# Will this change to a Trainium2 kernel pass its check?

The kernel runs 3 model parts in a row (swinl, vae, smol135) on the 8 cores of one Trainium2 chip. It is written with Tile and Bass and kept as a source tree under src/, which a build step joins into one file. The check builds it, runs it in the instruction-level simulator with the race detector on, and compares the outputs with a reference. The source before the change passes.

## The change

~~~diff
--- a/src/schedule.py
+++ b/src/schedule.py
@@ -47,7 +47,6 @@
     v_qkv.keys_values(k)
     v_qkv.tail_queries(k)
     tail.part(k)
-    tail.combine(k)
 def smol(k):
     m_qkv.run(k)
     cache.pad_scores(k)
@@ -75,15 +74,16 @@
     consts.build_group_mean(k, v_config.CH // v_config.GROUPS, v_config.ROWS / v_config.N)
     consts.build_edge(k, k.nc.inline_tensor(EDGES, name="edges"))
     tail.key_mask(k)
-def prepare_rest(k, stream):
+def loads_ahead(k, stream):
     stream.run(v_plan.loads(k))
+    for i in range(2):
+        stream.run(m_plan.key_load(k, i))
+    m_plan.COLS.blank(k)
+    stream.run(m_plan.weight_loads(k))
+    stream.run(m_plan.value_loads(k))
     v_plan.COLS.turn(k)
     conv.bias(k)
-    for i in range(2):
-        stream.run(m_plan.key_load(k, i))
-    stream.run(m_plan.value_loads(k))
-    m_plan.COLS.blank(k)
-    stream.run(m_plan.weight_loads(k))
+def cache_ahead(k, stream):
     m_plan.COLS.turn(k)
     cache.rotations(k)
     cache.blanks(k)
@@ -100,11 +100,17 @@
         stream = Stream(k)
         prepare(k, stream)
         swinl(k, stream)
-        prepare_rest(k, stream)
-        vae(k)
-        s_store.run(k)
-        smol(k)
-        v_qkv.own_queries(k)
-        own.spread(k)
-        own.run(k)
+        loads_ahead(k, stream)
+        with tc.manual_schedule(engines={ENG.Pool}):
+            vae(k)
+            s_store.turn(k)
+            s_store.send(k)
+            own.spread(k)
+            tail.combine(k)
+            cache_ahead(k, stream)
+            smol(k)
+            s_store.store(k)
+            v_qkv.own_queries(k)
+            own.run(k)
+            own.store(k)
 
--- a/src/smol/plan.py
+++ b/src/smol/plan.py
@@ -24,7 +24,7 @@
         sb("m_k1", [PARTS, TILES, DH], "s_mlp", "v_conv2"),
         sb("m_kT", [PARTS, pairs, PAIRS * 128], "s_mlp", "m_attn"),
         sb("m_knew", [PARTS, pairs], "v_gn1", "m_attn"),
-        sb("m_v", [PARTS, pairs, TILES, DH], "s_mlp", "m_attn"),
+        sb("m_v", [PARTS, pairs, TILES, DH], "v_gn1", "m_attn"),
         sb("m_rot", [DH, 2, DH], "v_gn1", "m_in"),
         sb("m_sel", [TOK, SEQ], "v_gn1", "m_in"),
         sb("m_stack", [PARTS, 32], "v_gn1", "m_attn"),
@@ -86,5 +86,5 @@
 def key_load(k, i):
     return [Load(f"m_k{i % 2}", [(k.sb(f"m_k{i % 2}")[:], _cache(k, "k")[:, i])])]
 def value_loads(k):
-    return [Load("m_v", [(k.sb("m_v")[:, i], _cache(k, "v")[:, i])]) for i in range(SEQ * KV)]
+    return [Load("m_v", [(k.sb("m_v")[:, i], _cache(k, "v")[:, i]) for i in range(SEQ * KV)])]
 
--- a/src/swinl/config.py
+++ b/src/swinl/config.py
@@ -7,6 +7,7 @@
 QK_ROWS = CG + 2 * PER
 KT = CH // 128
 HT = HID // 128
+PIECE = 6
 ROW_TILES = ((0, 128), (128, 128), (256, 64))
 SPLIT = PER * WIN // 2
 OWN = WIN // 2
--- a/src/swinl/mlp.py
+++ b/src/swinl/mlp.py
@@ -1,6 +1,6 @@
 from src.common.base import FN
 from src.common.norms import shift
-from src.swinl.config import HT, KT, OWN, TILE
+from src.swinl.config import HT, KT, OWN, PIECE, TILE
 from src.swinl.plan import COLS
 STEP, RING = 3, 4
 STEPS = HT // STEP
@@ -10,7 +10,7 @@
         m = s * STEP + n
         out = acc[:, n * OWN : (n + 1) * OWN]
         for t in range(KT):
-            left = k.sb("s_wup")[:, t, m * 128 : (m + 1) * 128]
+            left = k.sb(f"s_wup{m // PIECE}")[:, t, m % PIECE * 128 : (m % PIECE + 1) * 128]
             nc.tensor.matmul(out, lhsT=left, rhs=k.sb("s_h2")[:, t, :], start=t == 0, stop=t == KT - 1)
     for n in range(STEP):
         m = s * STEP + n
@@ -21,7 +21,7 @@
 def _down(k, s):
     for m in range(s * STEP, (s + 1) * STEP):
         for o in range(KT):
-            left = k.sb("s_wdown")[:, m, o * 128 : (o + 1) * 128]
+            left = k.sb(f"s_wdown{m // PIECE}")[:, m % PIECE, o * 128 : (o + 1) * 128]
             fresh = m == 0 and o % 3 == 0
             k.nc.tensor.matmul(_out(k, o), lhsT=left, rhs=k.sb("s_hid")[:, m, :], start=fresh, stop=m == HT - 1, skip_group_check=True)
 def _residual(k):
--- a/src/swinl/norm.py
+++ b/src/swinl/norm.py
@@ -4,12 +4,13 @@
 from src.swinl.plan import COLS
 def run(k):
     nc = k.nc
-    x, xn, mv, eye = k.sb("s_x"), k.sb("s_xn"), k.sb("s_mv"), k.sb("eye")
+    xn, mv, eye = k.sb("s_xn"), k.sb("s_mv"), k.sb("eye")
     turn = k.ps("s_turn0"), k.ps("s_turn1")
     for i, (r0, rn) in enumerate(ROW_TILES):
-        row_stats(k, x[:rn, i, :], k.sb("s_stats")[:rn, i], mv[:rn, i, 0:2], 384)
+        x = k.sb(f"s_x{i}")[:rn]
+        row_stats(k, x, k.sb("s_stats")[:rn, i], mv[:rn, i, 0:2], 384)
         inv_sqrt_log(k, mv[:rn, i, 2:3], mv[:rn, i, 1:2], EPS)
-        centre_scale(nc.vector, xn[:rn, i, :], x[:rn, i, :], mv[:rn, i, 0:1], mv[:rn, i, 2:3])
+        centre_scale(nc.vector, xn[:rn, i, :], x, mv[:rn, i, 0:1], mv[:rn, i, 2:3])
         for c in range(KT):
             nc.tensor.transpose(turn[c // 3][:, c % 3, r0 : r0 + rn], xn[:rn, i, c * 128 : (c + 1) * 128], eye[:rn, :rn])
     for c in range(KT):
--- a/src/swinl/plan.py
+++ b/src/swinl/plan.py
@@ -3,7 +3,7 @@
 from src.common.base import BF, F32, PARTS
 from src.common.stream import Load
 from src.common.vectors import Columns
-from src.swinl.config import CG, CH, CM, GROUPS, HANKEL, HANKEL_FIRST, HID, HT, KT, OWN, PER, QK_ROWS, ROW_TILES, TILE, WIN
+from src.swinl.config import CG, CH, CM, GROUPS, HANKEL, HANKEL_FIRST, HID, HT, KT, OWN, PER, PIECE, QK_ROWS, ROW_TILES, TILE, WIN
 COLS = Columns(
     "s",
     [("swinl_g_a", 128), ("swinl_b_a", 128), ("swinl_g_m", 128), ("swinl_b_m", 128), ("swinl_b_up", 128), ("swinl_b_down", 128)]
@@ -18,19 +18,19 @@
     tiles = len(ROW_TILES)
     out = COLS.plan("s_begin", "s_mlp")
     out += [
-        sb("s_x", [PARTS, tiles, CH], "s_norm", "s_norm"),
+        *[sb(f"s_x{i}", [PARTS, CH], "s_begin", "s_norm") for i in range(tiles)],
         sb("s_xn", [PARTS, tiles, CH], "s_norm", "s_norm"),
         sb("s_stats", [PARTS, tiles, 2, 6], "s_norm", "s_norm", F32),
         sb("s_mv", [PARTS, tiles, 3], "s_norm", "s_norm", F32),
         sb("s_hT", [PARTS, KT, WIN], "s_norm", "s_norm"),
-        sb("s_wqkv", [PARTS, 3, KT, CM], "s_norm", "s_norm"),
+        *[sb(f"s_w{n}", [PARTS, KT, CM], "s_begin", "s_norm") for n in "qkv"],
         sb("s_bqs", [CG, GROUPS], "s_norm", "s_norm", F32),
         sb("s_bv", [PARTS, CM], "s_norm", "s_norm"),
         sb("s_pick", [2 * PER, PER], "s_norm", "s_norm"),
         sb("s_q", [QK_ROWS, GROUPS, WIN], "s_norm", "s_attn"),
         sb("s_k", [QK_ROWS, GROUPS, PER, WIN], "s_norm", "s_attn"),
         sb("s_v", [PARTS, tiles, CM], "s_norm", "s_attn"),
-        sb("s_hankel", [PARTS, GROUPS * PER, HANKEL], "s_norm", "s_attn"),
+        *[sb(f"s_hankel{g}", [PARTS, PER, HANKEL], "s_begin", "s_attn") for g in range(GROUPS)],
         sb("s_sum", [PARTS, WIN], "s_norm", "s_attn"),
         sb("s_max", [PARTS, 3, PER], "s_norm", "s_attn", F32),
         sb("s_parts", [PARTS, 3, 2 * PER], "s_norm", "s_attn"),
@@ -39,16 +39,16 @@
         sb("s_mine", [CG, GROUPS, OWN], "s_attn", "s_swap"),
         sb("s_theirs0", [CG, GROUPS - 1, OWN], "s_norm", "s_swap"),
         sb("s_theirs1", [CG, 1, OWN], "s_norm", "s_swap"),
-        sb("s_wo", [CG, 2 * GROUPS, CH], "s_norm", "s_swap"),
-        sb("s_own", [TILE, 2, CH], "s_norm", "s_swap"),
+        *[sb(f"s_wo{i}", [CG, GROUPS, CH], "s_begin", "s_swap") for i in range(2)],
+        *[sb(f"s_own{i}", [TILE, CH], "s_begin", "s_swap") for i in range(2)],
         sb("s_bo", [1, CH], "s_norm", "s_swap"),
         sb("s_midb", [TILE, 2, CH], "s_swap", "s_mlp"),
         sb("s_midn", [TILE, 2, CH], "s_swap", "s_swap"),
         sb("s_stats2", [TILE, 2, 2, 6], "s_swap", "s_swap", F32),
         sb("s_mv2", [TILE, 2, 3], "s_swap", "s_swap", F32),
         sb("s_h2", [PARTS, KT, OWN], "s_swap", "s_mlp"),
-        sb("s_wup", [PARTS, KT, HID], "s_norm", "s_mlp"),
-        sb("s_wdown", [PARTS, HT, CH], "s_norm", "s_mlp"),
+        *[sb(f"s_wup{i}", [PARTS, KT, PIECE * 128], "s_begin", "s_mlp") for i in range(HT // PIECE)],
+        *[sb(f"s_wdown{i}", [PARTS, PIECE, CH], "s_begin", "s_mlp") for i in range(HT // PIECE)],
         sb("s_hid", [PARTS, HT, OWN], "s_mlp", "s_mlp"),
         sb("s_yT", [PARTS, KT, OWN], "s_mlp", "v_tail"),
         sb("s_y", [TILE, 2, CH], "v_gn1", "v_tail"),
@@ -71,32 +71,32 @@
     out += [ps(f"s_o{i}", [TILE, 2, 512], "s_swap", "s_swap") for i in range(2)]
     return out
 def first_loads(k):
-    ins, x, w = k.ins, k.sb("s_x"), k.sb("s_wqkv")
-    out = [Load("s_x", [(x[:rn, i, :], ins["swinl_x"][r0 : r0 + rn, :])]) for i, (r0, rn) in enumerate(ROW_TILES)]
+    out = [Load(f"s_x{i}", [(k.sb(f"s_x{i}")[:rn], k.ins["swinl_x"][r0 : r0 + rn, :])]) for i, (r0, rn) in enumerate(ROW_TILES)]
     out += COLS.loads(k, "scalar")
-    return out + [Load("s_wqkv", [(w[:, j], ins[f"swinl_w_{n}"].rearrange("(t p) c -> p t c", p=PARTS))]) for j, n in enumerate("qkv")]
+    return out + [Load(f"s_w{n}", [(k.sb(f"s_w{n}")[:], k.ins[f"swinl_w_{n}"].rearrange("(t p) c -> p t c", p=PARTS))]) for n in "qkv"]
 def _row(k, name, width):
     return k.ins[name].rearrange("(a c) -> a c", a=1).to_broadcast([PARTS, width])
 def attention_loads(k):
-    bias, table, out = k.ins["swinl_pos_bias"][:, :], k.sb("s_hankel"), []
+    bias, out = k.ins["swinl_pos_bias"][:, :], []
     for g in range(GROUPS):
         at = bias.offset + HANKEL_FIRST + g * PER * bias.ap[0][0]
         src = bass.AP(bias.tensor, at, [[1, PARTS], [bias.ap[0][0], PER], [1, HANKEL]])
-        out.append(Load("s_hankel", [(table[:, g * PER : (g + 1) * PER], src)]))
-    return out + [Load("s_bv", [(k.sb("s_bv")[:], _row(k, "swinl_b_v", CM))])]
+        out.append(Load(f"s_hankel{g}", [(k.sb(f"s_hankel{g}")[:], src)]))
+    return out[:1] + [Load("s_bv", [(k.sb("s_bv")[:], _row(k, "swinl_b_v", CM))])] + out[1:]
 def own_rows(k):
     half = k.pid % 2
     for i in range(2):
-        k.nc.sync.dma_start(out=k.sb("s_own")[:, i, :], in_=k.ins["swinl_x"][bass.ds(half * OWN + i * TILE, TILE), :])
+        k.nc.sync.dma_start(out=k.sb(f"s_own{i}")[:], in_=k.ins["swinl_x"][bass.ds(half * OWN + i * TILE, TILE), :])
     for i, at in enumerate((half * CM, CM - half * CM)):
         src = k.ins["swinl_w_o"][bass.ds(at, CM), :].rearrange("(g p) c -> p g c", p=CG)
-        k.nc.sync.dma_start(out=k.sb("s_wo")[:, i * GROUPS : (i + 1) * GROUPS], in_=src)
+        k.nc.sync.dma_start(out=k.sb(f"s_wo{i}")[:], in_=src)
 def mlp_loads(k):
-    up, down = k.sb("s_wup"), k.sb("s_wdown")
     out = [Load("s_bo", [(k.sb("s_bo")[:], k.ins["swinl_b_o"].rearrange("(a c) -> a c", a=1))])]
-    out += [Load("s_wup", [(up[:, t], k.ins["swinl_w_up"][t * PARTS : (t + 1) * PARTS, :])]) for t in range(KT)]
-    for t in range(0, HT, 4):
-        src = k.ins["swinl_w_down"][t * PARTS : (t + 4) * PARTS, :].rearrange("(t p) c -> p t c", p=PARTS)
-        out.append(Load("s_wdown", [(down[:, t : t + 4], src)]))
+    width = PIECE * PARTS
+    for i in range(HT // PIECE):
+        here = slice(i * width, (i + 1) * width)
+        up = k.ins["swinl_w_up"][:, here].rearrange("(t p) c -> p t c", p=PARTS)
+        down = k.ins["swinl_w_down"][here, :].rearrange("(t p) c -> p t c", p=PARTS)
+        out += [Load(f"s_wup{i}", [(k.sb(f"s_wup{i}")[:], up)]), Load(f"s_wdown{i}", [(k.sb(f"s_wdown{i}")[:], down)])]
     return out
 
--- a/src/swinl/proj.py
+++ b/src/swinl/proj.py
@@ -12,16 +12,16 @@
 def base(k):
     for i in range(2):
         bias = (k.sb("ones")[0:1, :TILE], k.sb("s_bo"))
-        _add(k, i, [(k.sb("eye")[:TILE, :TILE], k.sb("s_own")[:, i, :]), bias], start=True)
+        _add(k, i, [(k.sb("eye")[:TILE, :TILE], k.sb(f"s_own{i}")), bias], start=True)
 def sums(k):
     early = GROUPS - 1
-    mine, wo, rows = k.sb("s_mine"), k.sb("s_wo"), [slice(i * TILE, (i + 1) * TILE) for i in range(2)]
+    mine, wo, rows = k.sb("s_mine"), (k.sb("s_wo0"), k.sb("s_wo1")), [slice(i * TILE, (i + 1) * TILE) for i in range(2)]
     for i in range(2):
-        _add(k, i, [(mine[:, g, rows[i]], wo[:, g]) for g in range(GROUPS)])
+        _add(k, i, [(mine[:, g, rows[i]], wo[0][:, g]) for g in range(GROUPS)])
     for i in range(2):
-        _add(k, i, [(k.sb("s_theirs0")[:, g, rows[i]], wo[:, GROUPS + g]) for g in range(early)])
+        _add(k, i, [(k.sb("s_theirs0")[:, g, rows[i]], wo[1][:, g]) for g in range(early)])
     for i in range(2):
-        _add(k, i, [(k.sb("s_theirs1")[:, 0, rows[i]], wo[:, GROUPS + early])], stop=True)
+        _add(k, i, [(k.sb("s_theirs1")[:, 0, rows[i]], wo[1][:, early])], stop=True)
 def norm(k):
     nc, mv, turn = k.nc, k.sb("s_mv2"), k.ps("s_turn2")
     for i in range(2):
--- a/src/swinl/qkv.py
+++ b/src/swinl/qkv.py
@@ -10,19 +10,20 @@
 def scaled_bias(k):
     k.nc.vector.tensor_scalar(out=k.sb("s_bqs")[:], in0=COLS.cols(k, "swinl_b_q", GROUPS, CG), scalar1=SCALE, scalar2=None, op0=ALU.mult)
 def queries_keys(k, g):
-    nc, w, hT = k.nc, k.sb("s_wqkv"), k.sb("s_hT")
-    for j, acc in enumerate((k.ps("s_qp"), k.ps("s_kp"))):
+    nc, hT = k.nc, k.sb("s_hT")
+    for n in "qk":
+        acc, w = k.ps(f"s_{n}p"), k.sb(f"s_w{n}")
         for t in range(KT):
-            nc.tensor.matmul(acc[:], lhsT=w[:, j, t, g * CG : (g + 1) * CG], rhs=hT[:, t, :], start=t == 0, stop=t == KT - 1)
+            nc.tensor.matmul(acc[:], lhsT=w[:, t, g * CG : (g + 1) * CG], rhs=hT[:, t, :], start=t == 0, stop=t == KT - 1)
     out = k.sb("s_q")[:CG, g, :][:, ::-1]
     nc.scalar.activation(out=out, in_=k.ps("s_qp")[:], func=FN.Identity, bias=k.sb("s_bqs")[:, g : g + 1], scale=SCALE)
     for h in range(PER):
         d = slice(h * DH, (h + 1) * DH)
         nc.scalar.activation(out=k.sb("s_k")[d, g, h, :], in_=k.ps("s_kp")[d], func=FN.Identity, bias=COLS.col(k, "swinl_b_k", g, CG)[d])
 def values(k, i):
-    nc, w, hT, acc = k.nc, k.sb("s_wqkv"), k.sb("s_hT"), k.ps("s_vp")
+    nc, w, hT, acc = k.nc, k.sb("s_wv"), k.sb("s_hT"), k.ps("s_vp")
     r, n = ROW_TILES[i]
     for t in range(KT):
-        nc.tensor.matmul(acc[:n], lhsT=hT[:, t, r : r + n], rhs=w[:, 2, t, :], start=t == 0, stop=t == KT - 1)
+        nc.tensor.matmul(acc[:n], lhsT=hT[:, t, r : r + n], rhs=w[:, t, :], start=t == 0, stop=t == KT - 1)
     nc.vector.tensor_add(out=k.sb("s_v")[:n, i, :], in0=acc[:n], in1=k.sb("s_bv")[:n])
 
--- a/src/swinl/scores.py
+++ b/src/swinl/scores.py
@@ -9,7 +9,7 @@
     nc.vector.tensor_tensor_reduce(
         out=k.sb("s_sum")[:n],
         in0=s,
-        in1=k.sb("s_hankel")[:n, g * PER + h, t : t + WIN],
+        in1=k.sb(f"s_hankel{g}")[:n, h, t : t + WIN],
         scale=1.0,
         scalar=LOWEST,
         op0=ALU.add,
@@ -41,7 +41,7 @@
             if step == 0:
                 left, right = k.sb("s_k")[:, g, h, r : r + n], k.sb("s_q")[:, g, cols]
             else:
-                left, right = k.sb("eye")[:, :n], k.sb("s_hankel")[:, g * PER + h, r + cols.start : r + cols.stop]
+                left, right = k.sb("eye")[:, :n], k.sb(f"s_hankel{g}")[:, h, r + cols.start : r + cols.stop]
             nc.tensor.matmul(out, lhsT=left, rhs=right, start=step == 0 and bank in fresh, stop=step == 1, skip_group_check=True)
             fresh.discard(bank)
     out = k.sb(f"s_p{u % 3}")[:n].rearrange("p h t -> p (h t)").rearrange("p (b c) -> p b c", b=2)
--- a/src/swinl/store.py
+++ b/src/swinl/store.py
@@ -1,14 +1,15 @@
 from src.common.exchange import stores_at_root, to_root
 from src.swinl.config import KT, TILE
-def run(k):
+def turn(k):
     nc, y = k.nc, k.sb("s_y")
     for i in range(2):
-        turn = k.ps("s_yturn")
+        acc = k.ps("s_yturn")
         for c in range(KT):
-            nc.tensor.transpose(turn[:, c, :], k.sb("s_yT")[:, c, i * TILE : (i + 1) * TILE], k.sb("eye")[:])
-        nc.vector.tensor_copy(out=y[:, i, :], in_=turn[:].rearrange("p c n -> p (c n)"))
-    every = k.sb("s_all")
-    to_root(k, every, y[:])
+            nc.tensor.transpose(acc[:, c, :], k.sb("s_yT")[:, c, i * TILE : (i + 1) * TILE], k.sb("eye")[:])
+        nc.scalar.copy(out=y[:, i, :], in_=acc[:].rearrange("p c n -> p (c n)"))
+def send(k):
+    to_root(k, k.sb("s_all"), k.sb("s_y")[:])
+def store(k):
     rows = lambda r: k.outs[0][r * 2 * TILE : (r + 1) * 2 * TILE, :].rearrange("(i p) c -> p i c", p=TILE)
-    stores_at_root(k, [(rows(r), every[:, r]) for r in range(8)])
+    stores_at_root(k, [(rows(r), k.sb("s_all")[:, r]) for r in range(8)])
 
--- a/src/vae/own.py
+++ b/src/vae/own.py
@@ -50,8 +50,9 @@
         for t in range(KT):
             nc.tensor.transpose(turn[:, t * 128 : (t + 1) * 128], y[:, t, i * TILE : (i + 1) * TILE], k.sb("eye")[:])
         nc.scalar.copy(out=k.sb("v_y")[:, i, :], in_=turn)
+    to_root(k, k.sb("v_all"), k.sb("v_y")[:], range(IN))
+def store(k):
+    at = lambda r, i: r * N + i * TILE
     every = k.sb("v_all")
-    to_root(k, every, k.sb("v_y")[:], range(IN))
-    at = lambda r, i: r * N + i * TILE
     stores_at_root(k, [(k.outs[1][at(r, i) : at(r, i) + n, :], every[:n, r, i, :]) for r, i, n in key_tiles()])
 
--- a/src/vae/plan.py
+++ b/src/vae/plan.py
@@ -72,6 +72,6 @@
     out = COLS.loads(k)
     tall = lambda src: src.rearrange("(t p) c -> p t c", p=PARTS)
     for i in (1, 2):
-        out += [Load(f"v_wc{i}", [(k.sb(f"v_wc{i}")[:, j], tall(k.ins[f"vae_w_c{i}"][j]))]) for j in range(3)]
+        out += [Load(f"v_wc{i}", [(k.sb(f"v_wc{i}")[:, j], tall(k.ins[f"vae_w_c{i}"][j])) for j in range(3)])]
     return out + [Load(f"v_w{n}", [(k.sb(f"v_w{n}")[:], tall(k.ins[f"vae_w_{n}"]))]) for n in "kvqo"]
 
~~~

## Review

The change reorders src/schedule.py, splits several swinl tiles and puts the tail of the kernel under a manual schedule for the Pool engine. This look asks what order src/schedule.py holds before the change and which phases it names.

~~~text
$ cat -n src/schedule.py | sed -n '1,80p'
1	from contextlib import ExitStack
2	import numpy as np
3	from src.common import consts
4	from src.common.arena import Arena
5	from src.common.base import CORES, ENG, Kit
6	from src.common.stream import Stream
7	from src.smol import attend as m_attend
8	from src.smol import cache
9	from src.smol import config as m_config
10	from src.smol import mlp as m_mlp
11	from src.smol import plan as m_plan
12	from src.smol import qkv as m_qkv
13	from src.swinl import attention, mix, proj
14	from src.swinl import mlp as s_mlp
15	from src.swinl import norm as s_norm
16	from src.swinl import plan as s_plan
17	from src.swinl import qkv as s_qkv
18	from src.swinl import store as s_store
19	from src.vae import config as v_config
20	from src.vae import conv, own, tail
21	from src.vae import norm as v_norm
22	from src.vae import plan as v_plan
23	from src.vae import qkv as v_qkv
24	STEPS = (
25	    *("s_begin", "s_norm", "s_attn", "s_swap", "s_mlp"),
26	    *("v_gn1", "v_conv1", "v_conv2", "v_gn3", "v_tail"),
27	    *("m_in", "m_attn", "m_mlp", "end"),
28	)
29	EDGES = np.array([[r > 0, r < v_config.IN - 1] for r in range(CORES)], np.float32)
30	def all_buffers():
31	    return consts.plan("s_begin", "end") + s_plan.plan() + v_plan.plan() + m_plan.plan()
32	def swinl(k, stream):
33	    with k.tc.manual_schedule(engines={ENG.PE, ENG.Activation, ENG.DVE}):
34	        s_norm.run(k)
35	        attention.run(k)
36	    mix.swap(k)
37	    proj.base(k)
38	    proj.run(k)
39	    s_mlp.run(k)
40	def vae(k):
41	    v_norm.take_over(k, k.sb("s_yT"))
42	    v_norm.first(k)
43	    conv.first(k)
44	    v_norm.second(k)
45	    conv.second(k)
46	    v_norm.third(k)
47	    v_qkv.keys_values(k)
48	    v_qkv.tail_queries(k)
49	    tail.part(k)
50	    tail.combine(k)
51	def smol(k):
52	    m_qkv.run(k)
53	    cache.pad_scores(k)
54	    m_attend.scores(k)
55	    m_attend.values(k)
56	    m_attend.shares(k)
57	    m_attend.mix(k)
58	    m_mlp.project(k)
59	    m_mlp.hidden(k)
60	    m_mlp.down(k)
61	    m_mlp.finish(k)
62	def prepare(k, stream):
63	    s_plan.COLS.blank(k)
64	    stream.run(s_plan.first_loads(k))
65	    consts.build(k)
66	    k.nc.scalar.preload_act_table_set("natural_log_exp_and_others")
67	    s_qkv.prepare(k)
68	    stream.run(s_plan.attention_loads(k))
69	    s_plan.own_rows(k)
70	    stream.run(s_plan.mlp_loads(k))
71	    s_plan.COLS.turn(k)
72	    s_qkv.scaled_bias(k)
73	    v_qkv.blank(k)
74	    v_norm.blank(k)
75	    consts.build_group_mean(k, v_config.CH // v_config.GROUPS, v_config.ROWS / v_config.N)
76	    consts.build_edge(k, k.nc.inline_tensor(EDGES, name="edges"))
77	    tail.key_mask(k)
78	def prepare_rest(k, stream):
79	    stream.run(v_plan.loads(k))
80	    v_plan.COLS.turn(k)
~~~

src/schedule.py orders phases from s_begin to end in STEPS, and all_buffers at line 30 plans buffers by those steps. This look asks how the remaining lines of src/schedule.py order vae, the s_store run, smol and own before the change.

~~~text
$ cat -n src/schedule.py | sed -n '78,125p'
78	def prepare_rest(k, stream):
79	    stream.run(v_plan.loads(k))
80	    v_plan.COLS.turn(k)
81	    conv.bias(k)
82	    for i in range(2):
83	        stream.run(m_plan.key_load(k, i))
84	    stream.run(m_plan.value_loads(k))
85	    m_plan.COLS.blank(k)
86	    stream.run(m_plan.weight_loads(k))
87	    m_plan.COLS.turn(k)
88	    cache.rotations(k)
89	    cache.blanks(k)
90	    pairs = m_config.SEQ * m_config.KV
91	    for i in range(pairs):
92	        cache.turn_keys(k, i)
93	        if i + 2 < pairs:
94	            stream.run(m_plan.key_load(k, i + 2))
95	def run(tc, ins, outs):
96	    arena = Arena(STEPS, all_buffers())
97	    with ExitStack() as stack:
98	        arena.open(tc, stack)
99	        k = Kit(tc, ins, outs, arena)
100	        stream = Stream(k)
101	        prepare(k, stream)
102	        swinl(k, stream)
103	        prepare_rest(k, stream)
104	        vae(k)
105	        s_store.run(k)
106	        smol(k)
107	        v_qkv.own_queries(k)
108	        own.spread(k)
109	        own.run(k)
~~~

The old order at lines 101 to 109 is prepare, swinl, prepare_rest, vae, s_store, smol, own_queries, spread and run. This look asks how src/common/arena.py places tiles and what happens when memory runs short.

~~~text
$ cat -n src/common/arena.py | sed -n '1,63p'
1	from math import prod
2	from src.common.base import BF, F32, size_of
3	SBUF_BYTES = 204 * 1024
4	BANK_BYTES = 2048
5	BANKS = 8
6	class Buf:
7	    space, unit = "sbuf", 64
8	    def __init__(self, name, shape, dtype, first, last):
9	        self.name, self.shape, self.dtype, self.first, self.last = name, list(shape), dtype, first, last
10	        self.units = -(-prod(self.shape[1:]) * size_of(dtype) // self.unit)
11	class Bank(Buf):
12	    space, unit = "psum", BANK_BYTES
13	    def __init__(self, name, shape, dtype, first, last, at=None):
14	        super().__init__(name, shape, dtype, first, last)
15	        self.at = at
16	def first_fit(bufs, span, limit):
17	    placed = []
18	    hand = [b for b in bufs if getattr(b, "at", None) is not None]
19	    rest = sorted((b for b in bufs if b not in hand), key=lambda b: -b.units * (1 + span(b)[1] - span(b)[0]))
20	    start = {}
21	    for b in hand + rest:
22	        lo, hi = span(b)
23	        busy = sorted((s, s + n) for s, n, l, h in placed if l <= hi and lo <= h)
24	        at = getattr(b, "at", None)
25	        if at is None:
26	            at = 0
27	            for s, e in busy:
28	                if s - at >= b.units:
29	                    break
30	                at = max(at, e)
31	        assert at + b.units <= limit, f"{b.name}: no room ({at + b.units} of {limit} units)"
32	        placed.append((at, b.units, lo, hi))
33	        start[b.name] = at
34	    return start
35	class Arena:
36	    def __init__(self, steps, bufs):
37	        order = {s: i for i, s in enumerate(steps)}
38	        span = lambda b: (order[b.first], order[b.last])
39	        self.bufs = {b.name: b for b in bufs}
40	        assert len(self.bufs) == len(bufs), [b.name for b in bufs if self.bufs[b.name] is not b]
41	        sb = [b for b in bufs if b.space == "sbuf"]
42	        self.start = first_fit(sb, span, SBUF_BYTES // Buf.unit)
43	        self.start |= first_fit([b for b in bufs if b.space == "psum"], span, BANKS)
44	        self.high = max(self.start[b.name] + b.units for b in sb) * Buf.unit
45	        self.tiles, self.pools = {}, {}
46	    def open(self, tc, stack):
47	        self.pools["sbuf"] = stack.enter_context(tc.sbuf_pool(name="arena", bufs=1))
48	        self.pools["psum"] = stack.enter_context(tc.psum_pool(name="banks", bufs=1))
49	    def _tile(self, name, space):
50	        b = self.bufs[name]
51	        assert b.space == space, name
52	        if name not in self.tiles:
53	            at = self.start[name] * b.unit
54	            self.tiles[name] = self.pools[space].tile(b.shape, b.dtype, name=name, offset=at)
55	        return self.tiles[name]
56	    def sbuf(self, name):
57	        return self._tile(name, "sbuf")
58	    def psum(self, name):
59	        return self._tile(name, "psum")
60	def sb(name, shape, first, last, dtype=BF):
61	    return Buf(name, shape, dtype, first, last)
62	def ps(name, shape, first, last, dtype=F32, at=None):
63	    return Bank(name, shape, dtype, first, last, at)
~~~

In src/common/arena.py first_fit places every buffer by its span of steps at a fixed offset, asserts at line 31 when the limit fails, and _tile creates the pool tile on first use. This look asks which spans src/vae/plan.py gives its tiles.

~~~text
$ cat -n src/vae/plan.py | sed -n '1,76p'
1	from src.common.arena import ps, sb
2	from src.common.base import BF, F32, PARTS
3	from src.common.stream import Load
4	from src.common.vectors import Columns
5	from src.vae.config import CH, HALO, IN, KT, N, PACKET, ROWS, TAIL, TILE
6	VECTORS = ("g_r1", "b_r1", "b_c1c", "time", "g_r2", "b_r2", "b_c2c", "g_at", "b_at", "b_q", "b_k", "b_v", "b_o")
7	COLS = Columns("v", [(f"vae_{n}", 128) for n in VECTORS], {f"vae_{n}": CH for n in VECTORS})
8	def norm_plan():
9	    return [
10	        sb("v_bn", [PARTS, KT, 6], "v_gn1", "v_gn3", F32),
11	        sb("v_mv", [PARTS, KT, 2], "v_gn1", "v_gn3", F32),
12	        sb("v_send1", [PARTS, 16], "v_gn1", "v_gn1", F32),
13	        sb("v_recv1", [PARTS, 10, 16], "s_norm", "v_gn1", F32),
14	        sb("v_send2", [PARTS, 8], "v_conv1", "v_conv1", F32),
15	        sb("v_recv2", [PARTS, 8, 8], "s_norm", "v_conv1", F32),
16	        sb("v_send3", [PARTS, 8 + KT * TAIL], "v_conv2", "v_gn3", F32),
17	        sb("v_recv3", [PARTS, 8, 8 + KT * TAIL], "s_norm", "v_tail", F32),
18	        sb("v_sum", [PARTS, 8], "v_gn1", "v_gn3", F32),
19	        sb("v_coef", [PARTS, 5, KT], "v_gn1", "v_gn3", F32),
20	        ps("v_mean", [PARTS, 8], "v_gn1", "v_gn3"),
21	    ]
22	def conv_plan():
23	    return [
24	        sb("v_x", [PARTS, KT, N + 2 * HALO], "v_gn1", "v_conv2"),
25	        sb("v_h1", [PARTS, KT, N + 4], "v_gn1", "v_conv1"),
26	        sb("v_bias1", [PARTS, KT], "v_gn1", "v_conv1", F32),
27	        sb("v_y1", [PARTS, KT, N + 2], "v_conv1", "v_conv2", F32),
28	        sb("v_h2", [PARTS, KT, N + 2], "v_conv1", "v_conv2"),
29	        sb("v_x3", [PARTS, KT, N], "v_conv2", "m_mlp", F32),
30	    ] + [ps(f"v_c{i}_{o}", [PARTS, 256], f"v_conv{i}", f"v_conv{i}") for i in (1, 2) for o in range(KT)]
31	def tail_plan():
32	    return [
33	        sb("v_h3t", [PARTS, KT, TAIL], "v_gn3", "v_tail"),
34	        sb("v_qt", [PARTS, KT, TAIL], "v_tail", "v_tail"),
35	        sb("v_keymask", [1, N], "s_norm", "v_tail"),
36	        sb("v_pt", [TAIL, N], "v_tail", "v_tail"),
37	        sb("v_ptT", [TILE, 2, TAIL], "v_tail", "v_tail"),
38	        sb("v_part", [TAIL, CH // 2 + 2], "v_tail", "v_tail", F32),
39	        sb("v_parts", [TAIL, 8, CH // 2 + 2], "s_norm", "v_tail", F32),
40	        sb("v_share", [TAIL, 4, IN], "v_tail", "v_tail", F32),
41	        sb("v_diag", [TAIL, IN, TAIL], "v_tail", "v_tail"),
42	        sb("v_mixt", [PARTS, KT, TAIL], "v_tail", "v_tail"),
43	        sb("v_yt", [PARTS, KT, TAIL], "v_tail", "m_in"),
44	        ps("v_qtp", [PARTS, 3, KT, TAIL], "v_tail", "v_tail"),
45	        ps("v_st", [TAIL, N], "v_tail", "v_tail"),
46	        ps("v_ptp", [TILE, 2, TAIL], "v_tail", "v_tail", BF),
47	        ps("v_ot", [TAIL, CH], "v_tail", "v_tail"),
48	    ]
49	def own_plan():
50	    return [
51	        sb("v_q", [PARTS, KT, N], "v_tail", "m_mlp"),
52	        sb("v_packet", [PARTS, PACKET], "s_norm", "m_mlp"),
53	        sb("v_packets", [PARTS, IN, PACKET], "s_norm", "m_mlp"),
54	        sb("v_p", [TILE, 2, ROWS], "m_in", "m_mlp"),
55	        sb("v_soft", [TILE, 2, 3], "m_in", "m_mlp", F32),
56	        sb("v_pT", [TILE, 2, 2 * IN, TILE], "m_in", "m_mlp"),
57	        sb("v_mixT", [PARTS, KT, N], "m_in", "m_mlp"),
58	        sb("v_yT", [PARTS, KT, N], "m_in", "m_mlp"),
59	        sb("v_y", [TILE, 2, CH], "m_in", "m_mlp"),
60	        sb("v_all", [TILE, IN, 2, CH], "m_in", "m_mlp"),
61	        ps("v_s", [TILE, 2, 512], "m_in", "m_mlp"),
62	        ps("v_pTp", [TILE, 1024], "m_in", "m_mlp", BF),
63	        ps("v_wide", [PARTS, 512], "m_in", "m_mlp"),
64	    ]
65	def plan():
66	    out = COLS.plan("s_swap", "m_mlp")
67	    out += [sb(f"v_wc{i}", [PARTS, 3, KT, CH], "s_swap", f"v_conv{i}") for i in (1, 2)]
68	    out += [sb(f"v_w{n}", [PARTS, KT, CH], "s_swap", "m_mlp" if n in "qo" else "v_gn3") for n in "qkvo"]
69	    out += [sb("v_h3", [PARTS, KT, N], "v_gn3", "m_mlp"), ps("v_kp", [PARTS, 2, 512], "v_gn3", "v_gn3"), ps("v_vp", [TILE, 2, CH], "v_gn3", "v_gn3")]
70	    return out + norm_plan() + conv_plan() + tail_plan() + own_plan()
71	def loads(k):
72	    out = COLS.loads(k)
73	    tall = lambda src: src.rearrange("(t p) c -> p t c", p=PARTS)
74	    for i in (1, 2):
75	        out += [Load(f"v_wc{i}", [(k.sb(f"v_wc{i}")[:, j], tall(k.ins[f"vae_w_c{i}"][j]))]) for j in range(3)]
76	    return out + [Load(f"v_w{n}", [(k.sb(f"v_w{n}")[:], tall(k.ins[f"vae_w_{n}"]))]) for n in "kvqo"]
~~~

src/vae/plan.py showed the span v_gn3 to m_mlp for v_h3. cache_ahead now comes after tail.combine although the diff context ends m_k1 at v_conv2. Which spans does src/smol/plan.py give m_k0, m_k1 and the PSUM banks?

~~~text
$ cat -n src/smol/plan.py | sed -n '1,80p'
1	from src.common.arena import ps, sb
2	from src.common.base import BF, F32, PARTS, SHARD
3	from src.common.stream import Load
4	from src.common.vectors import Columns
5	from src.smol.config import CH, COLS as WIDTH, DH, G, HC, HP, KT, KV, PAIRS, QKV, SEQ, TILES, TOK
6	COLS = Columns(
7	    "m",
8	    [("smol135_g_a", 128), ("smol135_g_m", 128), ("smol135_cos", 32), ("smol135_sin", 32)],
9	    {"smol135_g_a": CH, "smol135_g_m": CH, "smol135_cos": 32, "smol135_sin": 32},
10	    twice=("smol135_cos", "smol135_sin"),
11	)
12	def shards():
13	    cache = {f"smol135_{n}_past": (SHARD, None, None, None) for n in "kv"}
14	    return cache | {f"smol135_w_{n}": (None, SHARD) for n in ("gate", "up")} | {"smol135_w_down": (SHARD, None)}
15	def plan():
16	    pairs = SEQ * KV
17	    out = COLS.plan("v_gn1", "m_mlp")
18	    out += [
19	        sb("m_wqkv", [PARTS, KT, QKV], "v_gn1", "m_in"),
20	        sb("m_wo", [PARTS, 2, G, CH], "v_gn1", "m_mlp"),
21	        sb("m_wgu", [PARTS, KT, 2 * HC], "v_gn1", "m_mlp"),
22	        sb("m_wd", [HP, 2, CH], "v_gn1", "m_mlp"),
23	        sb("m_k0", [PARTS, TILES, DH], "s_mlp", "v_conv2"),
24	        sb("m_k1", [PARTS, TILES, DH], "s_mlp", "v_conv2"),
25	        sb("m_kT", [PARTS, pairs, PAIRS * 128], "s_mlp", "m_attn"),
26	        sb("m_knew", [PARTS, pairs], "v_gn1", "m_attn"),
27	        sb("m_v", [PARTS, pairs, TILES, DH], "s_mlp", "m_attn"),
28	        sb("m_rot", [DH, 2, DH], "v_gn1", "m_in"),
29	        sb("m_sel", [TOK, SEQ], "v_gn1", "m_in"),
30	        sb("m_stack", [PARTS, 32], "v_gn1", "m_attn"),
31	        sb("m_q", [PARTS, pairs, 64], "v_gn1", "m_attn"),
32	        sb("m_vnew", [PARTS, pairs * DH], "v_gn1", "m_attn"),
33	        sb("m_xg", [PARTS, KT, TOK], "m_in", "m_in"),
34	        sb("m_sq", [PARTS, 4, TOK], "m_in", "m_in"),
35	        sb("m_rms", [TOK, 4], "m_in", "m_mlp", F32),
36	        sb("m_x", [TOK, CH], "m_in", "m_mlp"),
37	        sb("m_qkv", [TOK, QKV], "m_in", "m_in"),
38	        sb("m_own", [DH, 12, SEQ], "m_in", "m_in"),
39	        sb("m_p", [PARTS, WIDTH], "m_attn", "m_attn"),
40	        sb("m_pT", [PARTS, 6, 128], "m_attn", "m_attn"),
41	        sb("m_max", [PARTS, 4], "m_attn", "m_attn", F32),
42	        sb("m_side", [1, 8, 128], "m_attn", "m_attn", F32),
43	        sb("m_weight", [PARTS, 32], "m_attn", "m_attn"),
44	        sb("m_pv", [PARTS, pairs * DH], "m_attn", "m_attn"),
45	        sb("m_mix", [PARTS, SEQ, 2, G], "v_gn1", "m_mlp"),
46	        sb("m_mixes", [PARTS, 8, 2 * SEQ * G], "v_gn1", "m_mlp"),
47	        sb("m_mid", [TOK, CH], "m_mlp", "m_mlp", F32),
48	        sb("m_midb", [TOK, CH], "m_mlp", "m_mlp"),
49	        sb("m_junk", [TOK, CH], "m_mlp", "m_mlp"),
50	        sb("m_midT", [PARTS, KT, TOK], "m_mlp", "m_mlp"),
51	        sb("m_gate", [TOK, HC], "m_mlp", "m_mlp", F32),
52	        sb("m_hid", [TOK, HC], "m_mlp", "m_mlp"),
53	        sb("m_hidT", [HP, 2, TOK], "m_mlp", "m_mlp"),
54	        sb("m_part", [PARTS, KT * TOK], "v_gn1", "m_mlp", F32),
55	        sb("m_parts", [PARTS, 8, KT * TOK], "v_gn1", "m_mlp", F32),
56	        sb("m_sum", [PARTS, KT, TOK], "m_mlp", "m_mlp", F32),
57	        sb("m_out", [TOK, CH], "m_mlp", "m_mlp"),
58	        *[ps(f"m_kTp{i}", [PARTS, 4, 128], "s_mlp", "v_conv2", BF) for i in range(2)],
59	        ps("m_xp", [TOK, 512], "m_in", "m_in", BF),
60	        ps("m_qkvp", [TOK, 2, 512], "m_in", "m_in"),
61	        ps("m_small", [PARTS, 512], "m_in", "m_in"),
62	        ps("m_s", [PARTS, 2, 512], "m_attn", "m_attn"),
63	        ps("m_pTp", [PARTS, 6, 128], "m_attn", "m_attn", BF),
64	        ps("m_few", [PARTS, 512], "m_attn", "m_attn"),
65	        ps("m_o", [TOK, 2, 512], "m_mlp", "m_mlp"),
66	        ps("m_turn2", [PARTS, 8, TOK], "m_mlp", "m_mlp", BF),
67	        ps("m_mid2", [PARTS, 512], "m_mlp", "m_mlp"),
68	    ]
69	    return out
70	def _tall(out, src):
71	    return [(out[:, 0:4], src[0:512, :].rearrange("(t p) c -> p t c", p=PARTS)), (out[:64, 4], src[512:576, :])]
72	def weight_loads(k):
73	    ins, at, copies = k.ins, 0, []
74	    for n in "qkv":
75	        w = ins[f"smol135_w_{n}"]
76	        copies += _tall(k.sb("m_wqkv")[:, :, at : at + w.shape[1]], w)
77	        at += w.shape[1]
78	    out = COLS.loads(k) + [Load("m_wqkv", copies)]
79	    src = ins["smol135_w_o"].rearrange("(h g e) c -> h e g c", h=KV, g=G)
80	    out.append(Load("m_wo", [(k.sb("m_wo")[lo : lo + 64, s], src[i]) for i, (lo, s) in enumerate(((0, 0), (64, 0), (0, 1)))]))
~~~

In src/smol/plan.py lines 23, 24 and 58 end m_k0, m_k1 and both m_kTp banks at v_conv2, while cache_ahead now follows v_tail work, so later tiles may share the bytes of m_k0 and m_k1. Which spans and sizes does src/swinl/plan.py give the tiles that compete for placement?

~~~text
$ cat -n src/swinl/plan.py | sed -n '1,73p'
1	from concourse import bass
2	from src.common.arena import ps, sb
3	from src.common.base import BF, F32, PARTS
4	from src.common.stream import Load
5	from src.common.vectors import Columns
6	from src.swinl.config import CG, CH, CM, GROUPS, HANKEL, HANKEL_FIRST, HID, HT, KT, OWN, PER, QK_ROWS, ROW_TILES, TILE, WIN
7	COLS = Columns(
8	    "s",
9	    [("swinl_g_a", 128), ("swinl_b_a", 128), ("swinl_g_m", 128), ("swinl_b_m", 128), ("swinl_b_up", 128), ("swinl_b_down", 128)]
10	    + [("swinl_b_q", CG), ("swinl_b_k", CG)],
11	    dict.fromkeys(("swinl_g_a", "swinl_b_a", "swinl_g_m", "swinl_b_m", "swinl_b_down"), CH)
12	    | {"swinl_b_up": HID, "swinl_b_q": CM, "swinl_b_k": CM},
13	)
14	def shards():
15	    heads = {f"swinl_w_{n}": (None, "hbm") for n in "qkv"} | {f"swinl_b_{n}": ("hbm",) for n in "qkv"}
16	    return heads | {"swinl_x": (("core_a", "core_b"), None), "swinl_pos_bias": ("hbm", None)}
17	def plan():
18	    tiles = len(ROW_TILES)
19	    out = COLS.plan("s_begin", "s_mlp")
20	    out += [
21	        sb("s_x", [PARTS, tiles, CH], "s_norm", "s_norm"),
22	        sb("s_xn", [PARTS, tiles, CH], "s_norm", "s_norm"),
23	        sb("s_stats", [PARTS, tiles, 2, 6], "s_norm", "s_norm", F32),
24	        sb("s_mv", [PARTS, tiles, 3], "s_norm", "s_norm", F32),
25	        sb("s_hT", [PARTS, KT, WIN], "s_norm", "s_norm"),
26	        sb("s_wqkv", [PARTS, 3, KT, CM], "s_norm", "s_norm"),
27	        sb("s_bqs", [CG, GROUPS], "s_norm", "s_norm", F32),
28	        sb("s_bv", [PARTS, CM], "s_norm", "s_norm"),
29	        sb("s_pick", [2 * PER, PER], "s_norm", "s_norm"),
30	        sb("s_q", [QK_ROWS, GROUPS, WIN], "s_norm", "s_attn"),
31	        sb("s_k", [QK_ROWS, GROUPS, PER, WIN], "s_norm", "s_attn"),
32	        sb("s_v", [PARTS, tiles, CM], "s_norm", "s_attn"),
33	        sb("s_hankel", [PARTS, GROUPS * PER, HANKEL], "s_norm", "s_attn"),
34	        sb("s_sum", [PARTS, WIN], "s_norm", "s_attn"),
35	        sb("s_max", [PARTS, 3, PER], "s_norm", "s_attn", F32),
36	        sb("s_parts", [PARTS, 3, 2 * PER], "s_norm", "s_attn"),
37	        sb("s_rden", [CG, WIN], "s_attn", "s_attn", F32),
38	        sb("s_send", [CG, GROUPS, OWN], "s_attn", "s_swap"),
39	        sb("s_mine", [CG, GROUPS, OWN], "s_attn", "s_swap"),
40	        sb("s_theirs0", [CG, GROUPS - 1, OWN], "s_norm", "s_swap"),
41	        sb("s_theirs1", [CG, 1, OWN], "s_norm", "s_swap"),
42	        sb("s_wo", [CG, 2 * GROUPS, CH], "s_norm", "s_swap"),
43	        sb("s_own", [TILE, 2, CH], "s_norm", "s_swap"),
44	        sb("s_bo", [1, CH], "s_norm", "s_swap"),
45	        sb("s_midb", [TILE, 2, CH], "s_swap", "s_mlp"),
46	        sb("s_midn", [TILE, 2, CH], "s_swap", "s_swap"),
47	        sb("s_stats2", [TILE, 2, 2, 6], "s_swap", "s_swap", F32),
48	        sb("s_mv2", [TILE, 2, 3], "s_swap", "s_swap", F32),
49	        sb("s_h2", [PARTS, KT, OWN], "s_swap", "s_mlp"),
50	        sb("s_wup", [PARTS, KT, HID], "s_norm", "s_mlp"),
51	        sb("s_wdown", [PARTS, HT, CH], "s_norm", "s_mlp"),
52	        sb("s_hid", [PARTS, HT, OWN], "s_mlp", "s_mlp"),
53	        sb("s_yT", [PARTS, KT, OWN], "s_mlp", "v_tail"),
54	        sb("s_y", [TILE, 2, CH], "v_gn1", "v_tail"),
55	        sb("s_all", [TILE, 8, 2, CH], "v_gn1", "v_tail"),
56	        ps("s_turn0", [PARTS, 3, WIN], "s_norm", "s_norm", BF),
57	        ps("s_turn1", [PARTS, 3, WIN], "s_norm", "s_norm", BF),
58	        ps("s_qp", [CG, WIN], "s_norm", "s_norm"),
59	        ps("s_kp", [CG, WIN], "s_norm", "s_norm"),
60	        ps("s_vp", [PARTS, CM], "s_norm", "s_norm"),
61	        ps("s_mixp", [CG, WIN], "s_attn", "s_attn"),
62	        ps("s_den", [PARTS, WIN], "s_norm", "s_attn"),
63	        ps("s_turn2", [PARTS, KT, OWN], "s_swap", "s_swap", BF),
64	        ps("s_down", [PARTS, 2, 512], "s_mlp", "s_mlp"),
65	        ps("s_yturn", [TILE, KT, PARTS], "v_gn1", "v_tail", BF),
66	    ]
67	    out += [ps(f"s_s{i}", [PARTS, WIN], "s_norm", "s_attn") for i in range(2)]
68	    out += [ps(f"s_sT{i}", [PARTS, 2, 512], "s_attn", "s_attn") for i in range(2)]
69	    out += [ps(f"s_up{i}", [PARTS, 512], "s_mlp", "s_mlp") for i in range(4)]
70	    out += [sb(f"s_p{i}", [PARTS, PER, WIN], "s_attn", "s_attn") for i in range(3)]
71	    out += [ps(f"s_o{i}", [TILE, 2, 512], "s_swap", "s_swap") for i in range(2)]
72	    return out
73	def first_loads(k):
~~~

Which constants does src/vae/config.py hold, so that the sizes of competing tiles can be computed?

~~~text
$ grep -rnE '^(\w+(, \w+)* = |BF|F32|ENG|def size_of|    return)' src/vae/config.py
1:ROWS, CH, GROUPS = 768, 512, 32
2:EPS, SCALE = 1e-6, 0.044194174
3:N = 160
4:TILE = 80
5:IN = 5
6:LAST = ROWS - (IN - 1) * N
7:KT = CH // 128
8:TAIL = 16
9:HALO = 2
10:LOWEST = -3.0e38
11:KEYS, VALUES = 0, KT * N
12:PACKET = VALUES + 2 * CH
14:    return [(r, i, min(TILE, (LAST if r == IN - 1 else N) - i * TILE)) for r in range(IN) for i in range(2)]
~~~

Which constants does src/smol/config.py hold for the sizes of competing tiles?

~~~text
$ cat -n src/smol/config.py | sed -n '1,22p'
1	from src.common.base import CORES
2	TOK, CH, KV, G, DH, PAST, HID = 16, 576, 3, 3, 64, 2816, 1536
3	EPS, SCALE = 1e-6, 0.125
4	SEQ = TOK // CORES
5	HEADS = KV * G
6	QKV = (HEADS + 2 * KV) * DH
7	ROWS = KV * SEQ * G
8	TILES = PAST // 128
9	PAIRS = TILES // 2
10	HALVES = ((0, 6), (6, 5))
11	COLS = 768
12	NEW = 640
13	KT = 5
14	HC = HID // CORES
15	HP = 96
16	PAD = -3.0e38
17	ROW_PARTS = tuple((t, 128 if t < 4 else 64) for t in range(KT))
18	def row(h, b=0):
19	    return (h * SEQ + b) * G
20	def class_tiles(c):
21	    first, n = HALVES[c // 2]
22	    return [2 * (first + j) + c % 2 for j in range(n)]
~~~

m_k0 and m_k1 may now be used after another tile took their bytes. What do the docs say of tile release, overlapping offsets and manual schedule?

~~~text
$ grep -rnE 'manual_schedule|tile_critical|offset=|released tile|use.after.release|alternate_barrier_sems' docs
(library or docs, not printed)
~~~

The grep pointed to docs/trainium-docs/programming-models/02-tile.md lines 48 to 65. What happens when a tile on shared bytes is used again after a later tile was written there?

~~~text
$ cat -n docs/trainium-docs/programming-models/02-tile.md | sed -n '44,95p'
(library or docs, not printed)
~~~

02-tile.md line 48 says that a tile placed with offset= is held back at its first write until each tile written before it in the same place has been used for the last time, and line 62 that the compile ends in a deadlock when one instruction reads a tile and writes another that lies on the same bytes. Which column buffers does src/common/vectors.py place?

~~~text
$ cat -n src/common/vectors.py | sed -n '1,43p'
1	from src.common.arena import ps, sb
2	from src.common.base import BF, F32, PARTS
3	from src.common.stream import Load
4	class Columns:
5	    def __init__(self, tag, spec, sizes, twice=()):
6	        self.tag, self.spec, self.at, self.twice, n = tag, spec, {}, twice, 0
7	        for name, width in spec:
8	            self.at[name] = n
9	            n += -(-sizes[name] // width)
10	        self.n = n
11	        assert n <= PARTS, n
12	    def plan(self, first, last):
13	        t = self.tag
14	        return [
15	            sb(f"{t}_rows", [self.n, PARTS], first, first),
16	            sb(f"{t}_cols", [PARTS, self.n], first, last, F32),
17	            ps(f"{t}_turn", [PARTS, self.n], first, first, BF),
18	        ]
19	    def blank(self, k):
20	        if any(w < PARTS or k.ins[n].shape[-1] % w for n, w in self.spec):
21	            k.nc.vector.memset(k.sb(f"{self.tag}_rows")[:], 0.0)
22	    def loads(self, k, queue="sync"):
23	        rows, copies = k.sb(f"{self.tag}_rows"), []
24	        for name, width in self.spec:
25	            src = k.ins[name]
26	            src = src[:] if len(src.shape) == 1 else src[0, :]
27	            at, n = self.at[name], src.shape[0] // width
28	            for c in range(1 + (name in self.twice)):
29	                copies.append((rows[at : at + n, c * width : (c + 1) * width], src[: n * width].rearrange("(n w) -> n w", w=width)))
30	            if left := src.shape[0] - n * width:
31	                copies.append((rows[at + n : at + n + 1, :left], src[n * width :].rearrange("(n w) -> n w", n=1)))
32	        return [Load(f"{self.tag}_rows", copies, queue)]
33	    def turn(self, k):
34	        nc, t = k.nc, self.tag
35	        turn = k.ps(f"{t}_turn")
36	        nc.tensor.transpose(turn[:], k.sb(f"{t}_rows")[:], k.sb("eye")[: self.n, : self.n])
37	        nc.vector.tensor_copy(out=k.sb(f"{t}_cols")[:], in_=turn[:])
38	    def col(self, k, name, i=0, parts=PARTS):
39	        at = self.at[name] + i
40	        return k.sb(f"{self.tag}_cols")[:parts, at : at + 1]
41	    def cols(self, k, name, n, parts=PARTS):
42	        at = self.at[name]
43	        return k.sb(f"{self.tag}_cols")[:parts, at : at + n]
~~~

vectors.py lines 15 and 17 give rows and turn the first step alone, so m_rows and m_turn live at v_gn1 alone, yet their reader COLS.turn moves after the vae steps. First fit by weight puts m_rows at unit 2151, on v_y1 (2151 to 2192), and m_turn on bank 4 with v_c1_0 and v_ot. How does src/vae/conv.py write v_y1 and read v_c1_0?

~~~text
$ cat -n src/vae/conv.py | sed -n '1,21p'
1	from src.common.base import ALU, FN
2	from src.vae.config import HALO, KT, N
3	from src.vae.plan import COLS
4	def _taps(k, i, h, n):
5	    w = k.sb(f"v_wc{i}")
6	    acc = [k.ps(f"v_c{i}_{o}")[:, :n] for o in range(KT)]
7	    for t in range(KT):
8	        for o in range(KT):
9	            for j in range(3):
10	                first, last = t == 0 and j == 0, t == KT - 1 and j == 2
11	                k.nc.tensor.matmul(acc[o], lhsT=w[:, j, t, o * 128 : (o + 1) * 128], rhs=h[:, t, j : j + n], start=first, stop=last)
12	    return acc
13	def bias(k):
14	    k.nc.gpsimd.tensor_add(out=k.sb("v_bias1")[:], in0=COLS.cols(k, "vae_b_c1c", KT), in1=COLS.cols(k, "vae_time", KT))
15	def first(k):
16	    for o, acc in enumerate(_taps(k, 1, k.sb("v_h1"), N + 2)):
17	        k.nc.scalar.activation(out=k.sb("v_y1")[:, o, :], in_=acc, func=FN.Identity, bias=k.sb("v_bias1")[:, o : o + 1])
18	def second(k):
19	    for o, acc in enumerate(_taps(k, 2, k.sb("v_h2"), N)):
20	        x = k.sb("v_x")[:, o, HALO : HALO + N]
21	        k.nc.vector.scalar_tensor_tensor(out=k.sb("v_x3")[:, o, :], in0=acc, scalar=COLS.col(k, "vae_b_c2c", o), in1=x, op0=ALU.add, op1=ALU.add)
~~~

conv.py line 17 reads acc v_c1_0 and writes v_y1 in one scalar instruction, so waits from v_y1 to the m_rows transpose and from m_turn back to v_c1_0 would close a cycle. The cycle through m_rows, m_turn, v_c1_0 and v_y1 rests on computed offsets. s_all bytes after m_in were not followed to the end. Does the build refuse the order?

## Verdict

1. The change moves m_plan.COLS.turn from before vae to cache_ahead, after tail.combine. COLS.blank and the m_rows load stay before vae. The spans stay: vectors.py 15 and 17 with smol/plan.py 17 keep m_rows and m_turn at v_gn1 alone.
2. Before, the transpose at vectors.py 36 was written ahead of conv.first, so m_rows was finished before any v_conv1 tile.
3. SBUF by first_fit: in v_gn1 the units below 2151 are full (m_q 2127, m_vnew 2139, each 12 units). v_y1 (2592 bytes, 41 units, from v_conv1) lies at 2151 to 2192. m_rows (4 units) takes the first hole at v_gn1, 2151 to 2155, on v_y1.
4. PSUM: s_yturn bank 0, v_mean 1, m_kTp0 2, m_kTp1 3. Hence m_turn at bank 4; v_c1_0 also bank 4.
5. 02-tile.md 48: a first write waits for the last use of tiles written earlier there. So v_y1 (conv.py 17) waits for the m_rows transpose. That transpose writes m_turn, which waits for the last use of v_c1_0, the same instruction at conv.py 17. The cycle closes; it weighs most.
6. m_k0 and m_k1 (2749 to 2837), which smol/plan.py 23 and 24 end at v_conv2: no v_gn3 or v_tail tile computed there, so no such cycle.
7. Open: s_all bytes until s_store.store after smol. They weigh less.

Forecast: deadlock.

## The check

~~~text
tile_stack_swinl_vae_smol135.py: 32 modules, 1422 lines
E   concourse.bass_interp.DeadlockException: Deadlock detected!
E   Tile v_y1_3430 (needed by I-3431, InstActivation from src/vae/conv.py:17) is waiting for a slot of tag 'offset=137664 bytes=2592 bufs=1 align_bytes=32' of pool 'arena' (bufs=1); live tiles on the bytes of that tag's free slots: m_rows_3271.
E   If tiles on the same bytes must be live at the same time, give one of them other bytes, for example with offset= or a larger ring window.
Core 0 deadlocked waiting for tile slot v_y1_3430 (space=SB, bytes=331776, tag=Some("offset=137664 bytes=2592 bufs=1 align_bytes=32_arena_95")) in I-3431
Core 0 deadlocked waiting for tile slot v_y1_3430 (space=SB, bytes=331776, tag=Some("offset=137664 bytes=2592 bufs=1 align_bytes=32_arena_95")) in I-3432
Core 0 deadlocked waiting for tile slot v_y1_3430 (space=SB, bytes=331776, tag=Some("offset=137664 bytes=2592 bufs=1 align_bytes=32_arena_95")) in I-3433
Core 0 deadlocked waiting for tile slot v_y1_3430 (space=SB, bytes=331776, tag=Some("offset=137664 bytes=2592 bufs=1 align_bytes=32_arena_95")) in I-3434
(cores stuck: [0]; every core's waits and its program are in check.log)
1 failed
~~~

## Finding the cause

The check confirmed the deadlock: v_y1 at offset 137664, which is 64 times unit 2151, waits for m_rows. Open remains whether s_all, now stored after smol, holds bytes that a smol tile needs. Which line of src/smol/attend.py uses m_side, the tile computed at units 814 to 878 inside s_all?

~~~text
$ grep -rnE 'm_side|SwitchCoreId|gather\(|dma_start|gpsimd' src/smol
src/smol/mlp.py:43:    gather(k, k.sb("m_parts")[:], part[:])
src/smol/mlp.py:53:    nc.sync.dma_start(out=k.outs[2][:, :], in_=out[:])
src/smol/plan.py:42:        sb("m_side", [1, 8, 128], "m_attn", "m_attn", F32),
src/smol/cache.py:26:        nc.gpsimd.memset(k.sb(name)[:], 0.0)
src/smol/attend.py:32:    nc, m, side, acc, one = k.nc, k.sb("m_max"), k.sb("m_side"), k.ps("m_few")[0:1, 0:256].rearrange("a (i c) -> a i c", i=2), k.sb("eye32")
src/smol/attend.py:58:    gather(k, k.sb("m_mixes")[:], out[:].rearrange("p b s g -> p (b s g)"))
src/smol/qkv.py:12:    nc.gpsimd.tensor_tensor(out=sq[:], in0=x[:], in1=x[:], op=ALU.mult)
~~~

attend.py line 32 uses m_side in the function before the gather at line 58. By the computed units m_side shares bytes with s_all, so its first write waits for the s_all store, which schedule.py writes after smol. Does 02-tile.md say whether an If or Switch arm can be scheduled before instructions that the kernel wrote ahead of it?

~~~text
$ grep -rnE Switch docs/trainium-docs/programming-models/02-tile.md
(library or docs, not printed)
~~~

Where does tile.py define SwitchCoreId?

~~~text
$ grep -rnE SwitchCoreId lib/concourse/tile.py
(library or docs, not printed)
~~~

The docs grep pointed to 02-tile.md line 204, which says that a Switch inside a manual region keeps its place, and the definition of SwitchCoreId starts at tile.py line 2623. Does that place bind an arm on SP, so that the s_all store could not run before m_side?

~~~text
$ cat -n docs/trainium-docs/programming-models/02-tile.md | sed -n '196,216p'
(library or docs, not printed)
~~~

What does the SwitchCoreId docstring say of its engines and scheduling?

~~~text
$ cat -n lib/concourse/tile.py | sed -n '2623,2680p'
(library or docs, not printed)
~~~

Line 204 of 02-tile.md keeps a Switch in its place within a manual region, and the SwitchCoreId docstring says that engines not named bypass the arms; those lines did not show whether the SP store of s_all may precede m_side. Does the build pass once the m columns are turned before the vae steps?

The message names v_y1 at offset 137664 (unit 2151 of 64 bytes), held back by m_rows, for the activation at src/vae/conv.py line 17. vectors.py lines 15 and 17 with smol/plan.py line 17 let m_rows and m_turn live at v_gn1 alone, so first_fit laid v_y1, from v_conv1 on, over m_rows. The change moved m_plan.COLS.turn from before vae into cache_ahead, after tail.combine, while the m_rows load stayed before vae. The transpose at vectors.py line 36, which frees m_rows, writes m_turn on the PSUM bank of v_c1_0, by the first-fit computation bank 4. It therefore waits for the last read of v_c1_0, the same activation at conv.py line 17, and neither can start.

~~~diff
--- a/src/schedule.py
+++ b/src/schedule.py
@@ -83,8 +83,8 @@
     stream.run(m_plan.value_loads(k))
     v_plan.COLS.turn(k)
     conv.bias(k)
+    m_plan.COLS.turn(k)
 def cache_ahead(k, stream):
-    m_plan.COLS.turn(k)
     cache.rotations(k)
     cache.blanks(k)
     pairs = m_config.SEQ * m_config.KV
~~~

The build likely gets past v_y1, since m_rows is finished before conv.first is written, and the kernel likely passes. The remaining doubt is a second slot wait: m_side on the bytes of s_all, whose store is written after smol.

~~~text
tile_stack_swinl_vae_smol135.py: 32 modules, 1422 lines
Relative error of output 0 in the simulator: 4.280e-03
Relative error of output 1 in the simulator: 4.726e-03
Relative error of output 2 in the simulator: 5.642e-03
1 passed
~~~

The fix was run again with one part left out at a time (lines of the changed kernel):
- src/schedule.py:86: needed; without it: E   AssertionError: Releasing unallocated Tile BassTileRelease(name='I-9073', opcode='TileRelease', engine=EngineType.SP, debug=OpDebugInfo(op_name=None, tensorizer_id=None, filename='
- src/schedule.py:87: not needed, the check passes without it.

What is left of the fix, which passes:

~~~diff
--- a/src/schedule.py
+++ b/src/schedule.py
@@ -83,6 +83,7 @@
     stream.run(m_plan.value_loads(k))
     v_plan.COLS.turn(k)
     conv.bias(k)
+    m_plan.COLS.turn(k)
 def cache_ahead(k, stream):
     m_plan.COLS.turn(k)
     cache.rotations(k)
~~~

## Why

The change left the m_rows load before vae but moved the sole m_plan.COLS.turn behind it. By 02-tile.md line 48, a tile placed with offset= is held at its first write until each tile written before it in the same place has been used for the last time. The build stopped with v_y1 (src/vae/conv.py line 17) waiting for m_rows. The late transpose reads m_rows and writes m_turn, by first-fit computation on the PSUM bank of v_c1_0, which that activation reads: a cycle. With a turn added before vae the build passed, even with the late turn kept. The runs do not isolate v_c1_0 from later tiles on that bank.

In these runs, a first m_plan.COLS.turn written before vae held; a sole one written after vae, with the m_rows load before vae, failed.

Read before the verdict: src/schedule.py:1-80, src/schedule.py:78-125, src/common/arena.py:1-63, src/vae/plan.py:1-76, src/smol/plan.py:1-80, src/swinl/plan.py:1-73, src/smol/config.py:1-22, docs/trainium-docs/programming-models/02-tile.md:44-95, src/common/vectors.py:1-43, src/vae/conv.py:1-21.
